# Will this change to a Trainium2 kernel pass its check?

The kernel runs 3 model parts in a row (loftr, wavlm, wan) on the 8 cores of one Trainium2 chip. It is written with Tile and Bass and kept as a source tree under src/, which a build step joins into one file. The check builds it, runs it in the instruction-level simulator with the race detector on, and compares the outputs with a reference. The source before the change passes.

## The change

~~~diff
--- a/src/common/exchange.py
+++ b/src/common/exchange.py
@@ -1,15 +1,26 @@
 from contextlib import ExitStack
 from src.common.direct import send_all
 ALL = [list(range(8))]
+RING = 8
 GATHER, SCATTER, ROWS = "R p f -> S p R f", "R p S f -> S p R f", "R (S p) f -> S (R p) f"
 class Exchange:
     def __init__(self, tc):
-        self.tc, self.last = tc, None
+        self.tc, self.last, self.open, self.taken = tc, None, {}, 0
+    def _settle(self, stream):
+        if stream in self.open:
+            cc, slot, count, sources, _ = self.open.pop(stream)
+            cc.wait_inc(slot, count, acquire_for_writing=sources, block_collective=True)
+    def _take(self, slots, stream):
+        self._settle(stream)
+        self.taken += slots
+        for other in [o for o, sends in self.open.items() if self.taken - sends[-1] > RING]:
+            self._settle(other)
     def _sends(self, pairs, stream=None, **how):
         tc = self.tc
         with ExitStack() as stack:
             if self.last is not None:
                 stack.enter_context(tc.issue_after(self.last))
+            self._take(len(pairs) + 1, stream)
             outs = [dst for dst, _ in pairs]
             cc = stack.enter_context(tc.collective(replica_groups=ALL, shared_outs=outs, sems=len(pairs) + 1, stream=stream))
             *slots, sent = cc.sems
@@ -17,27 +28,30 @@
                 cc.remote_dma_broadcast_einops(dst, src, remote_sem=got, local_sem=sent, **how)
                 for got, (dst, src) in zip(slots, pairs)
             ]
-            own = tc.nc.gpsimd.remote_dma_broadcast_local_sem_inc * len(pairs)
-            cc.wait_inc(sent, own, acquire_for_writing=[src for _, src in pairs], block_collective=True)
             for got, inc, (dst, _) in zip(slots, incs, pairs):
                 cc.wait_inc(got, inc, acquire=[dst])
+            own = tc.nc.gpsimd.remote_dma_broadcast_local_sem_inc * len(pairs)
+            self.open[stream] = (cc, sent, own, [src for _, src in pairs], self.taken - len(pairs) - 1)
             self.last = cc.last_trigger.ins
     def gather(self, *pairs, pattern=GATHER, stream=None):
         self._sends(pairs, stream=stream, repeat=pattern)
     def scatter(self, *pairs, pattern=SCATTER):
         self._sends(pairs, rearrange=pattern)
+    def after(self, arrived):
+        pool = self.tc.nc.gpsimd
+        with self.tc.issue_after(self.last):
+            gate = pool.keepalive_nop([pool.lower_ap(arrived)])
+        self.last = gate.ins
     def direct(self, outs, parcels, targets, stream):
         tc = self.tc
         with ExitStack() as stack:
             if self.last is not None:
                 stack.enter_context(tc.issue_after(self.last))
+            self._take(2, stream)
             cc = stack.enter_context(tc.collective(
                 replica_groups=ALL, shared_outs=outs, sems=2, stream=stream, alternate_barrier_sems=True))
             send_all(tc, cc, parcels, targets, outs)
-    def quiet_gather(self, dst, src, pattern, after):
-        pool = self.tc.nc.gpsimd
-        with self.tc.issue_after(self.last):
-            gate = pool.keepalive_nop([pool.lower_ap(after)])
-        self.last = gate.ins
-        self._sends([(dst, src)], stream="quiet", repeat=pattern)
+    def finish(self):
+        for stream in list(self.open):
+            self._settle(stream)
 
--- a/src/schedule.py
+++ b/src/schedule.py
@@ -18,6 +18,8 @@
     return t[:, :, :, :].rearrange(pattern)
 def flat3(t):
     return t[:, :, :].rearrange("p a b -> p (a b)")
+def to_root(x, dst, src):
+    x.direct([dst[:, :, :]], lambda rank: [(dst[rank, :, :], src[:, :])], lambda rank: [0], "root")
 def run(tc, ins, outs):
     nc = tc.nc
     arena = Arena(nc)
@@ -72,7 +74,8 @@
     wan.cond(h, k, n)
     wan.modulation(h, k, n)
     x.gather((n["n_modg"][:, :].rearrange("p (r c) -> p r c", r=8), n["n_msend"][:, :]), stream="mod")
-    x.quiet_gather(y0_all[:, :, :], l["l_ynat"][:, :], "R p f -> S R p f", w["w_xg1"][:, :, :, :])
+    x.after(w["w_xg1"][:, :, :, :])
+    to_root(x, y0_all, l["l_ynat"])
     with s.block(h, "stream_cq0", gate=w["w_xg1"]):
         wan_loads.square(s, n, ins, "cq", range(0, 2))
     wavlm.feed_forward(h, k, w)
@@ -86,9 +89,9 @@
     wavlm.finish(h, k, w)
     wan.input_norm(h, k, n, w)
     x.gather((flat(n["n_ng"]), flat3(n["n_wn"])))
-    x.quiet_gather(
-        n["n_kv2g"][:, :, :, :, :].rearrange("p t a r c -> p (t a) r c"), flat(n["n_kvs2"], "p t a c -> p (t a) c"),
-        "R p j c -> S p j R c", n["n_ng"][:, :, :, :])
+    x.after(n["n_ng"][:, :, :, :])
+    x.gather((n["n_kv2g"][:, :, :, :, :].rearrange("p t a r c -> p (t a) r c"), flat(n["n_kvs2"], "p t a c -> p (t a) c")),
+             pattern="R p j c -> S p j R c", stream="quiet")
     wan.fold(h, n, range(3, 6))
     wan.keep_warm(h, k, 12)
     with s.block(h, "stream_cq3", gate=n["n_ng"]):
@@ -114,7 +117,8 @@
     with s.block(h, "stream_ffn"):
         wan_loads.feed_forward(s, n, ins)
     x.gather(*((flat(n[f"n_hg{c}"]), flat3(n[f"n_h3{c}"])) for c in range(4)))
-    x.quiet_gather(y1_all[:, :, :], w["w_ynat"][:, :], "R p f -> S R p f", n["n_hg3"][:, :, :, :])
+    x.after(n["n_hg3"][:, :, :, :])
+    to_root(x, y1_all, w["w_ynat"])
     y0 = outs[0]
     gate = nc.sync.keepalive_nop([nc.sync.lower_ap(n["n_hg3"][:, :, :, :])])
     with tc.issue_after(gate.ins):
@@ -125,7 +129,8 @@
     wan.feed_forward(h, k, n)
     x.scatter(*((flat(n[f"n_parts{c}"]), flat(n[f"n_part{c}"])) for c in range(4)))
     wan.finish(h, k, n)
-    x.gather((n["n_yall"][:, :, :], n["n_ynat"][:, :]))
+    x.direct([n["n_yall"][:, :, :]], lambda rank: [(n["n_yall"][:, rank, :], n["n_ynat"][:, :])], lambda rank: [0], "root")
+    x.finish()
     for half in range(2):
         dst = outs[2][:, half * 768 : half * 768 + 768].rearrange("(r p) f -> p r f", p=NA)
         (nc.sync, nc.scalar)[half].dma_start(out=dst, in_=n["n_yall"][half * 64 : half * 64 + 64, :, :])
--- a/src/wan/layer.py
+++ b/src/wan/layer.py
@@ -74,8 +74,7 @@
         qkv.values(h, t)
         h.pe.holds(*_names(t, "ng", "wf", "kq"), k["swap"], *h.bank[0:4], *h.bank[6:8])
         h.act.holds(t["n_v"], *h.bank[6:8])
-        h.pool.holds(*_names(t, "kq", "cs", "t1"))
-        h.dve.holds(*_names(t, "v", "cs", "t1", "t2", "rot"), *h.bank[0:4], *h.bank[6:8])
+        h.dve.holds(*_names(t, "v", "kq", "cs", "t1", "t2", "rot"), *h.bank[0:4], *h.bank[6:8])
 def self_attention(h, k, t):
     with h.section("wan_selfatt"):
         keys, rq = selfatt.scales(h, k, t)
--- a/src/wan/rope.py
+++ b/src/wan/rope.py
@@ -15,16 +15,14 @@
         lane.wait(pe, turned)
         lane.up(copy(t["n_cs"][:, b, :], view))
 def rotate(h, k, t, *, at, n, bank, buffer, free, table=0):
-    nc, pe, dve, pool = h.nc, h.pe, h.dve, h.pool
+    nc, pe, dve = h.nc, h.pe, h.dve
     x = t["n_kq"][:, at : at + n]
     done = pe.up(nc.tensor.matmul(bank[:, 0:n], lhsT=k["swap"][:, :], rhs=x, start=True, stop=True))
     cos, sin = (t["n_cs"][:, i, table : table + n] for i in (0, 1))
     t1, t2 = (t[name][:, buffer, 0:n] for name in ("n_t1", "n_t2"))
-    pool.wait(dve, free)
-    first = pool.up(nc.gpsimd.tensor_tensor(t1, x, cos, ALU.mult))
+    dve.wait(dve, free)
+    nc.vector.tensor_tensor(t1, x, cos, ALU.mult)
     dve.wait(pe, done)
-    dve.wait(dve, free)
     dve.then(nc.vector.tensor_tensor(t2, bank[:, 0:n], sin, ALU.mult))
-    dve.wait(pool, first)
     return dve.up(nc.vector.tensor_tensor(t["n_rot"][:, at : at + n], t1, t2, ALU.add))
 
~~~

## Review

The diff moves the wait on the send semaphore out of _sends and reroutes rotate from gpsimd to vector in src/wan/rope.py. This look, from the diff's hunks in src/schedule.py, is to find out in which order the collectives, gates and blocks are issued around those hunks.

~~~text
$ cat -n src/schedule.py | sed -n '62,141p'
62	    wan.keep_warm(h, k, 10)
63	    wavlm.vector_table(h, k, w)
64	    wavlm.attention(h, k, w, l["l_y"], l["l_y"][:, :, 0:NA])
65	    with s.block(h, "stream_mod", gate=w["w_vn"], small=[s.late]):
66	        wan_loads.late_small(h, s.late, nc.sync, n, ins)
67	        wan_loads.mod_columns(s, n, ins, 0)
68	        wan_loads.mod_columns(s, n, ins, 1)
69	        wavlm_loads.ffn_loads(s, w, ins)
70	        wan_loads.slot_columns(h, s, n, ins)
71	    x.gather(*((flat(w[f"w_xg{c}"]), flat3(w[f"w_nb{c}"])) for c in range(2)))
72	    wan.cond(h, k, n)
73	    wan.modulation(h, k, n)
74	    x.gather((n["n_modg"][:, :].rearrange("p (r c) -> p r c", r=8), n["n_msend"][:, :]), stream="mod")
75	    x.quiet_gather(y0_all[:, :, :], l["l_ynat"][:, :], "R p f -> S R p f", w["w_xg1"][:, :, :, :])
76	    with s.block(h, "stream_cq0", gate=w["w_xg1"]):
77	        wan_loads.square(s, n, ins, "cq", range(0, 2))
78	    wavlm.feed_forward(h, k, w)
79	    x.scatter(*((flat(w[f"w_parts{c}"]), flat(w[f"w_part{c}"])) for c in range(2)))
80	    wan.rope_tables(h, k, n)
81	    wan.spread(h, k, n)
82	    wan.fold(h, n, range(0, 3))
83	    wan.keep_warm(h, k, 8)
84	    with s.block(h, "stream_cq2", gate=w["w_parts1"]):
85	        wan_loads.square(s, n, ins, "cq", range(2, 3))
86	    wavlm.finish(h, k, w)
87	    wan.input_norm(h, k, n, w)
88	    x.gather((flat(n["n_ng"]), flat3(n["n_wn"])))
89	    x.quiet_gather(
90	        n["n_kv2g"][:, :, :, :, :].rearrange("p t a r c -> p (t a) r c"), flat(n["n_kvs2"], "p t a c -> p (t a) c"),
91	        "R p j c -> S p j R c", n["n_ng"][:, :, :, :])
92	    wan.fold(h, n, range(3, 6))
93	    wan.keep_warm(h, k, 12)
94	    with s.block(h, "stream_cq3", gate=n["n_ng"]):
95	        wan_loads.square(s, n, ins, "cq", range(3, 4))
96	        wan_loads.square(s, n, ins, "o", range(0, 1))
97	    wan.queries_keys(h, k, n)
98	    x.gather((n["n_sg"][:, :], n["n_srow"][:, :]), pattern="R p f -> S (R p) f")
99	    wan.values_rope(h, k, n)
100	    wan.keep_warm(h, k, 6, bank=5)
101	    with s.block(h, "stream_co", gate=n["n_sg"]):
102	        wan_loads.square(s, n, ins, "o", range(1, 4))
103	        wan_loads.square(s, n, ins, "co", range(0, 1))
104	    wan.self_attention(h, k, n)
105	    x.scatter((flat(n["n_recv"]), flat(n["n_send"])))
106	    wan.normal_keys(h, k, n)
107	    wan.turn_keys(h, k, n)
108	    wan.keep_warm(h, k, 3)
109	    wan.zeros(h, n)
110	    wavlm.rows_out(h, k, w)
111	    with s.block(h, "stream_last", gate=n["n_recv"]):
112	        wan_loads.square(s, n, ins, "co", range(1, 4))
113	    wan.token_stages(h, k, n, w)
114	    with s.block(h, "stream_ffn"):
115	        wan_loads.feed_forward(s, n, ins)
116	    x.gather(*((flat(n[f"n_hg{c}"]), flat3(n[f"n_h3{c}"])) for c in range(4)))
117	    x.quiet_gather(y1_all[:, :, :], w["w_ynat"][:, :], "R p f -> S R p f", n["n_hg3"][:, :, :, :])
118	    y0 = outs[0]
119	    gate = nc.sync.keepalive_nop([nc.sync.lower_ap(n["n_hg3"][:, :, :, :])])
120	    with tc.issue_after(gate.ins):
121	        nc.sync.dma_start(out=y0[0:512, :].rearrange("(r p) f -> r p f", p=NA), in_=y0_all[:, 0:NA, :])
122	        nc.sync.dma_start(out=y0[512:640, :].rearrange("(r p) f -> r p f", p=NB), in_=y0_all[:, NA:, :])
123	        nc.sync.dma_start(out=outs[1][:, :].rearrange("(r p) f -> r p f", p=NA), in_=y1_all[:, :, :])
124	    wan.keep_warm(h, k, 10)
125	    wan.feed_forward(h, k, n)
126	    x.scatter(*((flat(n[f"n_parts{c}"]), flat(n[f"n_part{c}"])) for c in range(4)))
127	    wan.finish(h, k, n)
128	    x.gather((n["n_yall"][:, :, :], n["n_ynat"][:, :]))
129	    for half in range(2):
130	        dst = outs[2][:, half * 768 : half * 768 + 768].rearrange("(r p) f -> p r f", p=NA)
131	        (nc.sync, nc.scalar)[half].dma_start(out=dst, in_=n["n_yall"][half * 64 : half * 64 + 64, :, :])
~~~

The schedule showed the order: quiet gathers at lines 75, 89 and 117, final gather at 128, and values_rope at 99 before the send at 105. From the import on line 2 of src/common/exchange.py, this look opens send_all: which semaphores does it use, who waits on them, and does a direct send use every rank?

~~~text
$ cat -n src/common/direct.py | sed -n '1,80p'
1	from concourse import mybir
2	from concourse.libnrt import PhysicalAddress, get_dma_mask_from_physical, logical_to_physical_core_id
3	NODE = 128
4	def physical(arm, rank):
5	    return logical_to_physical_core_id(arm.logical - arm.logical % 8 + rank)
6	def engines(arm, src, dst):
7	    return get_dma_mask_from_physical(physical(arm, src), physical(arm, dst))
8	def arrivals(arm, rank, targets):
9	    return sum(bin(engines(arm, s, rank)).count("1") for s in range(8) if rank in targets(s))
10	def send_all(tc, cc, parcels, targets, acquire):
11	    got, sent = cc.sems
12	    for arm in tc.SwitchCoreId([mybir.EngineType.Pool], n=NODE):
13	        rank = arm.logical % 8
14	        count = 0
15	        for to in targets(rank):
16	            pa = PhysicalAddress.from_phys(physical(arm, to), node_id=0)
17	            mask = engines(arm, rank, to)
18	            for dst, src in parcels(rank):
19	                cc.remote_dma(dst, src, remote_sem=got, local_sem=sent, pid=pa.pnc, routing_id=pa.rid, dma_engine_mask=mask)
20	                count += bin(mask).count("1")
21	        if count:
22	            cc.wait_inc(sent, count, acquire_for_writing=[src for _, src in parcels(rank)], block_collective=True)
23	        else:
24	            cc.wait_entry_barrier(synchronizes=acquire)
25	        total = arrivals(arm, rank, targets) * len(parcels(rank))
26	        if total:
27	            cc.wait_inc(got, total, acquire=acquire)
~~~

Lines 10-27 of src/common/direct.py showed the waits on both semaphores inside the arms, each only where its count is not zero; ranks outside targets get no arrival wait. The diff delays the send waits of sources n_kvs2, n_srow, n_msend, n_wn and w_nb; l_ynat and n_ynat go through direct, which waits at once. From those names, where is each placed and written across src/?

~~~text
$ grep -rnE 'l_ynat|kvs2|n_srow|"srow|n_msend|msend|n_wn|"wn|w_nb|"nb|w_ynat|n_ynat|"ynat|"yall|"kq"|n_kq|"t1"|n_t1' src
src/wan/layer.py:17:        h.dve.holds(t["n_msend"], k["vecs2"], h.bank[7])
src/wan/layer.py:60:        h.dve.holds(w["w_y"], w["w_c"], w["w_rs"], t["n_wn"], *h.bank[6:8])
src/wan/layer.py:66:        h.dve.holds(*_names(t, "kq", "bslot"), k["vecs2"], *h.bank[0:6])
src/wan/layer.py:75:        h.pe.holds(*_names(t, "ng", "wf", "kq"), k["swap"], *h.bank[0:4], *h.bank[6:8])
src/wan/layer.py:77:        h.pool.holds(*_names(t, "kq", "cs", "t1"))
src/wan/layer.py:78:        h.dve.holds(*_names(t, "v", "cs", "t1", "t2", "rot"), *h.bank[0:4], *h.bank[6:8])
src/wan/layer.py:116:        h.act.holds(*_names(t, "x2", "y", "ynat"), *h.bank[0:3])
src/wan/close.py:10:        out=t["n_wn"][:, :, :], kt=6, n=N, eps=EPS,
src/wan/close.py:24:    act.up(nc.scalar.copy(t["n_ynat"][:, :], view))
src/wan/crosskv.py:36:        lane.holds(t["n_kvs2"], at=lane.up(copy(t["n_kvs2"][:, tt, :, :], bank[:, 0:384].rearrange("p (a c) -> p a c", a=2))))
src/wan/rope.py:19:    x = t["n_kq"][:, at : at + n]
src/wan/rope.py:22:    t1, t2 = (t[name][:, buffer, 0:n] for name in ("n_t1", "n_t2"))
src/wan/plan.py:19:    ("n_kvs2", [128, 2, 2, 192], BF16, "W1", 18432),
src/wan/plan.py:28:    ("n_msend", [128, 9], F32, "CK", 16160),
src/wan/plan.py:33:    ("n_wn", [128, 6, 64], BF16, "AC", 29888),
src/wan/plan.py:38:    ("n_kq", [128, 1792], BF16, "AC", 0),
src/wan/plan.py:41:    ("n_t1", [128, 2, 512], BF16, "AC", 9216),
src/wan/plan.py:47:    ("n_srow", [1, 1024], BF16, "AC", 25280),
src/wan/plan.py:70:    ("n_ynat", [128, 768], BF16, "AC", 3072),
src/wan/mod.py:21:    dve.up(nc.vector.tensor_tensor(t["n_msend"][:, :], bank[:, 0:9], k["vecs2"][:, B_MOD : B_MOD + 9], ALU.add))
src/wan/qkv.py:42:            t["n_kq"][:, AT[slot] : AT[slot] + n], out, t["n_bslot"][:, slot : slot + 1],
src/wan/qkv.py:46:    act.up(nc.scalar.copy(t["n_srow"][0:1, 0:512], h.bank[4][0:1, :]))
src/wan/qkv.py:47:    act.holds(t["n_srow"], at=act.n)
src/wan/qkv.py:49:    dve.up(nc.vector.tensor_copy(t["n_srow"][0:1, 512:1024], h.bank[5][0:1, :]))
src/wan/qkv.py:50:    dve.holds(t["n_srow"], at=dve.n)
src/wavlm/layer.py:55:        h.act.holds(t["w_ynat"], h.bank[3])
src/wavlm/close.py:29:        act.holds(t[f"w_nb{c}"], at=act.up(nc.scalar.copy(t[f"w_nb{c}"][:, :, :], t["w_n"][:, 3 * c : 3 * c + 3, :])))
src/wavlm/close.py:46:    act.up(nc.scalar.copy(t["w_ynat"][:, :], view))
src/wavlm/plan.py:28:    *((f"w_nb{c}", [128, 3, 64], BF16, "AC", 34496 + 384 * c) for c in range(2)),
src/wavlm/plan.py:36:    ("w_ynat", [64, 768], BF16, "AC", 28352),
src/schedule.py:71:    x.gather(*((flat(w[f"w_xg{c}"]), flat3(w[f"w_nb{c}"])) for c in range(2)))
src/schedule.py:74:    x.gather((n["n_modg"][:, :].rearrange("p (r c) -> p r c", r=8), n["n_msend"][:, :]), stream="mod")
src/schedule.py:75:    x.quiet_gather(y0_all[:, :, :], l["l_ynat"][:, :], "R p f -> S R p f", w["w_xg1"][:, :, :, :])
src/schedule.py:88:    x.gather((flat(n["n_ng"]), flat3(n["n_wn"])))
src/schedule.py:90:        n["n_kv2g"][:, :, :, :, :].rearrange("p t a r c -> p (t a) r c"), flat(n["n_kvs2"], "p t a c -> p (t a) c"),
src/schedule.py:98:    x.gather((n["n_sg"][:, :], n["n_srow"][:, :]), pattern="R p f -> S (R p) f")
src/schedule.py:117:    x.quiet_gather(y1_all[:, :, :], w["w_ynat"][:, :], "R p f -> S R p f", n["n_hg3"][:, :, :, :])
src/schedule.py:128:    x.gather((n["n_yall"][:, :, :], n["n_ynat"][:, :]))
src/loftr/layer.py:84:        h.act.holds(t["l_ynat"], h.bank[1])
src/loftr/close.py:48:    return act.up(nc.scalar.copy(t["l_ynat"][:, :], view))
(41 lines in all)
~~~

The grep placed n_kvs2 at W1 18432 (src/wan/plan.py line 19), n_srow at AC 25280, n_wn at AC 29888, all three with later send waits now. This look reads that plan: which other tiles share those bytes, and which of them are loaded or written before the delayed wait?

~~~text
$ cat -n src/wan/plan.py | sed -n '1,80p'
1	from src.common.arena import BF16, F32
2	ROWS = [
3	    ("n_wmod", [128, 12, 1152], BF16, "W1", 36864),
4	    *((f"n_wo{q}", [128, 3, 1536], BF16, "W1", 9216 * q) for q in range(4)),
5	    *((f"n_wcq{q}", [128, 3, 1536], BF16, "W1", 36864 + 9216 * q) for q in range(4)),
6	    *((f"n_wco{q}", [128, 3, 1536], BF16, "W2", 9216 * q) for q in range(4)),
7	    ("n_wup", [128, 12, 560], BF16, "W1", 0),
8	    ("n_wdown", [112, 5, 1536], BF16, "W1", 13440),
9	    *((f"n_hg{c}", [128, 8, 3, 64], BF16, "W1", 36864 + 3072 * c) for c in range(4)),
10	    *((f"n_part{c}", [128, 8, 3, 64], BF16, "W1", 49152 + 3072 * c) for c in range(4)),
11	    *((f"n_parts{c}", [128, 8, 3, 64], BF16, "W1", 61440 + 3072 * c) for c in range(4)),
12	    ("n_raw", [128, 12, 3, 256], BF16, "W1", 0),
13	    ("n_wckv", [128, 12, 384], BF16, "WM", 18432),
14	    ("n_wf", [128, 6, 6, 128], BF16, "WF", 0),
15	    ("n_mem", [128, 2, 1536], BF16, "W2", 36864),
16	    ("n_memT", [128, 12, 256], BF16, "W2", 27648),
17	    ("n_junk", [128, 1536], BF16, "AC", 33472),
18	    ("n_junk32", [128, 2, 3, 128], F32, "W2", 30720),
19	    ("n_kvs2", [128, 2, 2, 192], BF16, "W1", 18432),
20	    ("n_kv2g", [128, 2, 2, 8, 192], BF16, "WM", 0),
21	    ("n_k2T", [128, 12, 256], BF16, "WM", 12288),
22	    ("n_modg", [128, 72], F32, "CK", 15456),
23	    ("n_mods", [128, 72], F32, "CK", 15744),
24	    ("n_sc", [128, 12], BF16, "CK", 16032),
25	    ("n_mod0", [128, 12], BF16, "CK", 16064),
26	    ("n_bslot", [128, 8], F32, "CK", 16096),
27	    ("n_btmp", [128, 6], F32, "CK", 16320),
28	    ("n_msend", [128, 9], F32, "CK", 16160),
29	    ("n_gg", [128, 12], F32, "CK", 16224),
30	    ("n_r2", [128, 2], F32, "CK", 16288),
31	    ("n_bias", [12, 4, 128], BF16, "CK", 7264),
32	    ("n_bckv", [1, 384], BF16, "CK", 5152),
33	    ("n_wn", [128, 6, 64], BF16, "AC", 29888),
34	    ("n_ng", [128, 8, 6, 64], BF16, "W2", 18432),
35	    ("n_csn", [128, 12, 64], BF16, "W1", 64512),
36	    ("n_dup", [128, 12, 128], BF16, "W2", 24576),
37	    ("n_cs", [128, 2, 768], BF16, "WM", 24576),
38	    ("n_kq", [128, 1792], BF16, "AC", 0),
39	    ("n_rot", [128, 1792], BF16, "AC", 3584),
40	    ("n_sqr", [128, 2, 512], BF16, "AC", 7168),
41	    ("n_t1", [128, 2, 512], BF16, "AC", 9216),
42	    ("n_t2", [128, 2, 512], BF16, "AC", 33472),
43	    ("n_rk", [128, 512], F32, "AC", 11264),
44	    ("n_p", [128, 3, 512], BF16, "AC", 13312),
45	    ("n_v", [128, 4, 256], BF16, "AC", 16384),
46	    ("n_pT", [128, 4, 768], BF16, "WM", 18432),
47	    ("n_srow", [1, 1024], BF16, "AC", 25280),
48	    ("n_sg", [8, 1024], BF16, "AC", 31424),
49	    ("n_neg", [128, 6], F32, "AC", 23296),
50	    ("n_tot", [128, 6], F32, "AC", 23328),
51	    ("n_rq", [128, 6], F32, "AC", 23360),
52	    ("n_send", [128, 8, 2, 64], BF16, "AC", 18432),
53	    ("n_recv", [128, 8, 2, 64], BF16, "AC", 20480),
54	    ("n_mixB", [128, 4, 64], BF16, "AC", 22784),
55	    ("n_x2", [128, 12, 64], F32, "W2", 36864),
56	    ("n_x2b", [128, 12, 64], BF16, "W2", 39936),
57	    ("n_x3", [128, 12, 64], F32, "W2", 41472),
58	    ("n_x3b", [128, 12, 64], BF16, "W2", 44544),
59	    ("n_q2p", [128, 6, 4, 64], BF16, "AC", 0),
60	    ("n_p2", [128, 6, 256], BF16, "AC", 3072),
61	    ("n_pT2", [128, 12, 128], BF16, "AC", 6144),
62	    ("n_cmix", [128, 12, 64], BF16, "AC", 9216),
63	    ("n_c", [128, 12, 64], F32, "AC", 10752),
64	    ("n_sq", [128, 12, 64], BF16, "AC", 13824),
65	    ("n_n", [128, 12, 64], BF16, "AC", 15360),
66	    *((f"n_h3{c}", [128, 3, 64], BF16, "AC", 16896 + 384 * c) for c in range(4)),
67	    ("n_rs", [128, 64], F32, "AC", 22528),
68	    ("n_hid", [112, 5, 512], BF16, "WM", 18432),
69	    ("n_y", [128, 12, 64], BF16, "AC", 0),
70	    ("n_ynat", [128, 768], BF16, "AC", 3072),
71	    ("n_yall", [128, 8, 768], BF16, "WM", 0),
72	]
~~~

Line 19 puts n_kvs2 at W1 18432; line 4 puts n_wo2 there too, and schedule line 102 loads it before the diff can settle stream quiet. w_nb1 ends inside n_junk (AC 33472). This look, following the Arena import and block gates, asks: which code places tiles by offset, opens a block, or writes n_junk?

~~~text
$ grep -rnE 'class Arena|class Streamer|class Stream|def (block|square|holds|put|place|tile|keep_warm|take|load)\b|n_junk"|w_part|"AC", 3[0-9]{4}|"W1", 1[0-9]{4}|n_wo|raw_tile|\.acquire|override|tile_critical|allow_race' src
src/wan/tokens.py:34:    pe.holds(*(t[f"n_wo{q}"] for q in range(4)), t["n_recv"], at=done[1])
src/wan/layer.py:18:def keep_warm(h, k, count, bank=7):
src/wan/crosskv.py:44:        act.then(nc.scalar.activation(t["n_junk"][:, :], _rows(t, tt), ACT.Square, accum_out=t["n_r2"][:, tt : tt + 1]))
src/wan/plan.py:4:    *((f"n_wo{q}", [128, 3, 1536], BF16, "W1", 9216 * q) for q in range(4)),
src/wan/plan.py:8:    ("n_wdown", [112, 5, 1536], BF16, "W1", 13440),
src/wan/plan.py:17:    ("n_junk", [128, 1536], BF16, "AC", 33472),
src/wan/plan.py:19:    ("n_kvs2", [128, 2, 2, 192], BF16, "W1", 18432),
src/wan/plan.py:42:    ("n_t2", [128, 2, 512], BF16, "AC", 33472),
src/wan/plan.py:48:    ("n_sg", [8, 1024], BF16, "AC", 31424),
src/wan/loads.py:38:def square(s, t, ins, name, parts):
src/wavlm/close.py:33:    (done,) = ffn.fold(h, k, parts=[t["w_parts0"], t["w_parts1"]], bias=t["w_bias"][:, 4, :], banks=[bank])
src/wavlm/plan.py:26:    ("w_c", [128, 6, 64], F32, "AC", 31424),
src/wavlm/plan.py:27:    ("w_n", [128, 6, 64], F32, "AC", 32960),
src/wavlm/plan.py:28:    *((f"w_nb{c}", [128, 3, 64], BF16, "AC", 34496 + 384 * c) for c in range(2)),
src/wavlm/plan.py:29:    ("w_hid", [128, 3, 512], BF16, "AC", 35264),
src/wavlm/plan.py:31:    *((f"w_part{c}", [128, 8, 3, 64], BF16, "W2", 6144 + 3072 * c) for c in range(2)),
src/wavlm/plan.py:32:    *((f"w_parts{c}", [128, 8, 3, 64], BF16, "W2", 12288 + 3072 * c) for c in range(2)),
src/schedule.py:79:    x.scatter(*((flat(w[f"w_parts{c}"]), flat(w[f"w_part{c}"])) for c in range(2)))
src/schedule.py:84:    with s.block(h, "stream_cq2", gate=w["w_parts1"]):
src/common/arena.py:11:class Arena:
src/common/arena.py:17:    def place(self, name, shape, dtype, region, offset=0):
src/common/stream.py:4:class Stream:
src/common/stream.py:11:    def block(self, h, name, gate=None, small=()):
src/common/stream.py:18:    def load(self, dst, src, holds, engine=None):
src/common/lanes.py:16:    def holds(self, *tensors, at=None):
src/common/lanes.py:42:        with self.tc.tile_critical(name=name, done=done):
src/common/matmul.py:38:def square(h, *, banks, w, x, bias, pick, ready, n=64):
src/loftr/plan.py:5:    ("l_wq", [128, 6, 768], BF16, "W1", 18432),
src/loftr/plan.py:31:    ("l_x1", [128, 6, 80], F32, "AC", 36864),
src/build.py:158:def load(name):
src/build.py:181:    def place(name):
~~~

w_part0 at W2 6144 shares bytes with n_wco0 (W2 0 to 9216), loaded at schedule line 103, and w_nb ends at 35264, where w_hid begins. The grep pointed to src/common/stream.py for block and load. This look asks: does a load in stream_co declare a tile write that waits on the n_kvs2 send, or only its gate?

~~~text
$ cat -n src/common/stream.py | sed -n '1,50p'
1	from contextlib import contextmanager
2	from src.common.lanes import Lane
3	RING = 12
4	class Stream:
5	    def __init__(self, tc):
6	        self.tc = tc
7	        self.ring = [Lane(tc, tc.nc.sync, f"ring{i}") for i in range(RING)]
8	        self.turn = 0
9	        self.at = {}
10	    @contextmanager
11	    def block(self, h, name, gate=None, small=()):
12	        with h.section(name, [*self.ring, *small]):
13	            if gate is not None:
14	                sp = self.tc.nc.sync
15	                h.sp.up(sp.keepalive_nop([sp.lower_ap(gate[:])]))
16	                h.sp.holds(gate)
17	            yield
18	    def load(self, dst, src, holds, engine=None):
19	        lane = self.ring[self.turn % RING]
20	        self.turn += 1
21	        engine = engine or self.tc.nc.sync
22	        if lane.n:
23	            engine.wait_ge(lane.sem, lane.n)
24	        lane.up(engine.dma_start(out=dst, in_=src), 16)
25	        lane.holds(holds, at=lane.n)
26	        return lane, lane.n
27	    def halves(self, key, dst, w, parts=2):
28	        src = weight_view(w)
29	        kt = src.shape[1]
30	        for i in range(parts):
31	            rows = slice(i * kt // parts, (i + 1) * kt // parts)
32	            self.at[(*key, i)] = self.load(dst[:, rows, :], src[:, rows, :], dst)
33	def weight_view(w):
34	    return w.rearrange("(k p) n -> p k n", p=128)
~~~

The earlier grep also pointed to src/common/lanes.py lines 16 and 42, where holds is defined and tile_critical is entered, and those lines did not show how holds order engines. This look asks: what does a held tensor on a lane wait for on entry to and exit from a section?

~~~text
$ cat -n src/common/lanes.py | sed -n '1,75p'
1	from contextlib import contextmanager
2	LN_EXP, GELU = "natural_log_exp_and_others", "gelu_apprx_tanh_and_others"
3	class Lane:
4	    def __init__(self, tc, engine, name):
5	        self.e, self.sem, self.n, self.held = engine, tc.alloc_semaphore(name), 0, []
6	    def up(self, ins, by=1):
7	        ins.then_inc(self.sem, by)
8	        self.n += by
9	        return self.n
10	    def then(self, ins):
11	        self.wait(self, self.up(ins))
12	        return self.n
13	    def wait(self, lane, count):
14	        if count:
15	            self.e.wait_ge(lane.sem, count)
16	    def holds(self, *tensors, at=None):
17	        self.held.append((at, [t[:] for t in tensors]))
18	class Hands:
19	    def __init__(self, tc):
20	        self.tc, self.nc = tc, tc.nc
21	        nc = tc.nc
22	        self.pe, self.act, self.dve, self.pool = (
23	            Lane(tc, e, n) for e, n in ((nc.tensor, "pe"), (nc.scalar, "act"), (nc.vector, "dve"), (nc.gpsimd, "pool"))
24	        )
25	        self.sp = Lane(tc, nc.sync, "sp")
26	        self.lanes = [self.pe, self.act, self.dve, self.pool, self.sp]
27	        self._me = {}
28	        self.bank = [nc.alloc_psum_tensor(f"bank{i}", [128, 512]) for i in range(8)]
29	    def me(self, engine):
30	        key = str(engine.engine)
31	        if key not in self._me:
32	            self._me[key] = engine.partition_id()
33	        return self._me[key]
34	    def table(self, name):
35	        self.nc.scalar.preload_act_table_set(name)
36	    @contextmanager
37	    def section(self, name, extra=()):
38	        done = {}
39	        lanes = [*self.lanes, *extra]
40	        for lane in lanes:
41	            lane.n, lane.held = 0, []
42	        with self.tc.tile_critical(name=name, done=done):
43	            yield
44	            for lane in lanes:
45	                assert lane.n or not lane.held, f"{name}: {lane.sem} holds tensors but never counts"
46	                if lane.n:
47	                    done[(lane.sem, lane.n)] = []
48	                for at, tensors in lane.held:
49	                    done.setdefault((lane.sem, at or lane.n), []).extend(tensors)
~~~

stream.py lines 18-26 add one wait, on the ring lane's own earlier loads (lines 22-23), and none on a send; lanes.py line 42 leaves section ordering to tile_critical. So line 102's write of n_wo2 over n_kvs2 rests on Tile. This look, from wait_inc and its acquire_for_writing argument in the diff, asks: which library lines define when a remote send's source becomes writable?

~~~text
$ grep -rnE 'acquire_for_writing|block_collective|def wait_inc|def tile_critical|def last_trigger' lib/concourse
(library or docs, not printed)
~~~

The grep pointed to lib/concourse/tile.py lines 629-806 for wait_inc, its writer hold and block_collective, and to open_sends.py line 656 for a check. This look reads wait_inc: what does Tile do to a write of a send's source placed in program order before the wait that names it?

~~~text
$ cat -n lib/concourse/tile.py | sed -n '727,806p'
(library or docs, not printed)
~~~

wait_inc's text showed that, of this core's writes to buffers in acquire_for_writing=, the later ones are held, so n_wo2's load, traced before the settling, gets no hold from it. The earlier grep pointed to open_sends.py line 656. This look reads that file's opening: what does it check or refuse about sources overwritten while sends are open?

~~~text
$ cat -n lib/concourse/open_sends.py | sed -n '1,80p'
(library or docs, not printed)
~~~

The lines read of open_sends.py concern ring resets (REBASE) and did not show a refusal for overwritten sources. The n_kvs2 wait stays open until line 116: 2 slots taken at line 89, then 2, 2 and 5 make 11, over RING 8. This look asks: what do docs/ say orders a remote send's source read for the race detector?

~~~text
$ grep -rnE '([Rr]ace detector|local_sem|happens.before|REBASE).*(source|send|read|queue|order|order|ring)|source.*(overwrit|reused|race)' docs
(library or docs, not printed)
~~~

The matching lines did not show what orders a send's source read. The grep of the library pointed to tile.py lines 607-679, on tokens, local_sem slots and what is never implied. This look asks: is a source's overwrite ordered by anything other than a traced acquire_for_writing wait, such as a later collective on another stream?

~~~text
$ cat -n lib/concourse/tile.py | sed -n '600,679p'
(library or docs, not printed)
~~~

tile.py lines 624-638 showed that, on the same groups, collectives of different streams carry separate tokens and that Tile tracks nothing about a local_sem send's completion; lines 643-644 leave the wait to the kernel. Shared DMA queues are named at line 627 as one other order, and whether the detector credits them is unread. Does the run report n_kvs2 against n_wo2?

## Verdict

1. The change moves each send wait from _sends to _settle: at the stream's next use, once more than RING (8) slots are taken, or in finish.
2. n_kvs2 (src/wan/plan.py line 19) lies at W1 18432, where n_wo2 (line 4, 9216 times 2) begins. Before, Pool executed the wait naming n_kvs2 inside schedule line 89's gather, ahead of the n_wo2 load at line 102.
3. Now stream quiet stays open: 2 slots at line 89, 2 at 98 and 2 at 105 make 6; 5 more at line 116 make 11, so it settles there, after line 102. By tile.py wait_inc, of this core's writes to the sources named, only later ones are held, and lines 636-638 say that a dependency on a local_sem send covers no completion.
4. The n_sg gate of stream_co waits for another stream's arrivals. The n_kv2g marker itself executes nothing; whether a peer's n_srow send still follows the n_kv2g arrivals is open. Whether shared DMA queues count as an order is open.
5. n_wn settles at line 98, n_srow at 105, n_send at 116. w_nb ends at AC 35264, where w_hid begins; n_junk overlaps w_nb, and when crosskv.py line 44 runs is open.
6. In rotate, n_t1 is now written and read on DVE. That is likely closed; n_yall outside rank 0 is open.
7. The n_kvs2 read against the n_wo2 write weighs most: data race.

Forecast: data race.

## The check

~~~text
tile_stack_loftr_wavlm_wan.py: 39 modules, 1993 lines
E   concourse.bass_interp.WorkerRaceCondition: Worker process crashed during simulation: 1 (exit code 1), 2 (exit code 1), 3 (exit code 1), 4 (exit code 1), 5 (exit code 1), 6 (exit code 1), 8 (exit code 1)
E   Worker 1 raised bass_rust.RaceCondition: Single-core race (core 0)
E   WRITE(timed_kernel/n_wo2_186) without proper synchronization with prior op READ(timed_kernel/n_kvs2_217) that updates collective_3_88 to 128, but this WRITE only waited on collective_3_88 >= 112. The prior op reads the source of core 0's remote-DMA group 26: 8 of 8 directions arrived; core 0 semaphore 124: arrival value 34, this WRITE is ordered after 32; core 4 semaphore 124: arrival value 40, this WRITE is ordered after 32; core 2 semaphore 124: arrival value 42, this WRITE is ordered after 32; core 1 semaphore 124: arrival value 40, this WRITE is ordered after 32; core 7 semaphore 124: arrival value 40, this WRITE is ordered after 32; core 3 semaphore 124: arrival value 42, this WRITE is ordered after 32; core 5 semaphore 124: arrival value 42, this WRITE is ordered after 32; core 6 semaphore 124: arrival value 42, this WRITE is ordered after 32 (semaphore values counted in increments since the start of the program). The current op is SDMA packets on HWDGE queue of SP (qSPDynamicHW) engines 0,1,2,3,4,5,6,7,8,9,10,11,12,13,14,15 (#74 on engine 0).
E   Prior Instruction I-3429 :  PL RemoteDMABroadcastHostgenTriggerAnt wait:S[monotonic_249]>=R[Pool_monotonic_249_cnt] out=[dt.bfloat16@timed_kernel/n_kv2g_218_set:[[6144, 128], [1, 6144]]] in=[dt.bfloat16@timed_kernel/n_kvs2_217_set:[[768, 128], [1, 768]]] contiguous_bytes=384 remote_sem=124 remote_sem_name=collective_2_88 local_sem_update=SyncUpdate(sync_type='semaphore', id=125, ant_name='collective_3_88', update_mode='sem-add-imm', update_value=16, update_reg=None) src_stride_d=0 src_stride_i=262144 src_stride_j=384 dst_stride_s=384 dst_stride_i=262144 dst_stride_j=3072 dim_i=128 dim_j=4 dst_shared=False cce=0 cce_dtype=0 replica_group_size=8 port_peer_only=False  layer=timed_kernel
E   Current Instruction I-3643 :  SP DMACopy wait:S[DMAHOSTGEN3_88]>=32 out=[dt.bfloat16@timed_kernel/n_wo2_186_set:[[4608, 128], [1536, 3], [1, 1536]]] in=[dt.bfloat16@wan_w_o_set+1179648:[[1536, 128], [196608, 3], [1, 1536]]] queue=qSPDynamicHW mode=Copy oob_is_err=True cce_op=AluOpType.bypass single_packet=False ant_dge_precooked=True  update:S[ring1]+=16 layer=timed_kernel
E   Prior READ AP: PhysicalAccessPattern(ap=[[768, 128], [192, 4], [1, 192]], offset=0, dtype=dt.bfloat16, dynamic_ap_info=None, memref='timed_kernel/n_kvs2_217', memsetref='timed_kernel/n_kvs2_217_set', shape_register=None, bass_ap=None)
E   Current WRITE AP: PhysicalAccessPattern(ap=[[4608, 128], [1536, 3], [1, 1536]], offset=0, dtype=dt.bfloat16, dynamic_ap_info=None, memref='timed_kernel/n_wo2_186', memsetref='timed_kernel/n_wo2_186_set', shape_register=None, bass_ap=None)
E   Shadow view of prior READ:1524
E   Shadow view of current WRITE:1702
E   Prior Instruction Traceback:
E     File "test_sim_stack_loftr_wavlm_wan.py", line 1161, in test_tile_stack_loftr_wavlm_wan
E       _rtest()
E     File "test_sim_stack_loftr_wavlm_wan.py", line 867, in test_tile_stack_loftr_wavlm_wan
E       _ret = tile_stack_loftr_wavlm_wan_kernel(tc, ins, outs)
E     File "src/main.py:19, in tile_stack_loftr_wavlm_wan_kernel
E       schedule__run(tc, ins, outs)
E     File "src/schedule.py:93, in schedule__run
E       x.gather((n["n_kv2g"][:, :, :, :, :].rearrange("p t a r c -> p (t a) r c"), schedule__flat(n["n_kvs2"], "p t a c -> p (t a) c")),
E     File "src/common/exchange.py:37, in gather
E       self._sends(pairs, stream=stream, repeat=pattern)
E     File "src/common/exchange.py:28, in _sends
E       cc.remote_dma_broadcast_einops(dst, src, remote_sem=got, local_sem=sent, **how)
E     File "concourse/tile.py", line 989, in remote_dma_broadcast_einops
E     File "concourse/bass.py", line 830, in remote_dma_broadcast_einops
E   Current Instruction Traceback:
E     File "test_sim_stack_loftr_wavlm_wan.py", line 1161, in test_tile_stack_loftr_wavlm_wan
E       _rtest()
E     File "test_sim_stack_loftr_wavlm_wan.py", line 867, in test_tile_stack_loftr_wavlm_wan
E       _ret = tile_stack_loftr_wavlm_wan_kernel(tc, ins, outs)
E     File "src/main.py:19, in tile_stack_loftr_wavlm_wan_kernel
E       schedule__run(tc, ins, outs)
E     File "src/schedule.py:105, in schedule__run
E       wan_loads__square(s, n, ins, "o", range(1, 4))
E     File "src/wan/loads.py:41, in wan_loads__square
E       s.load(t[f"n_w{name}{q}"][:, :, :], src[:, 3 * q : 3 * q + 3, :], t[f"n_w{name}{q}"])
E     File "src/common/stream.py:24, in load
E       lane.up(engine.dma_start(out=dst, in_=src), 16)
E   caused by RuntimeError: in instruction I-3643: OpDebugInfo(OpDebugInfoData { op_name: None, tensorizer_id: None, filename: Some("tile_stack_loftr_wavlm_wan.py"), lineno: Some(189), bass_funcname: Some("common_stream__Stream.load"), kernel_name: Some("test_tile_stack_loftr_wavlm_wan:timed_kernel"), 
E   (The other workers' errors are in this exception's `raised`, and on stderr.)
1 failed
~~~

## Finding the cause

The run answered yes: the write of n_wo2 lacks order with the send's read of n_kvs2, which raises collective_3_88 to 128 while the write waited for 112. This look reads the changed src/schedule.py around lines 93 and 105: between which lines can the settling of stream quiet stand before the n_wo2 load?

~~~text
$ cat -n src/schedule.py | sed -n '86,136p'
86	    wan.keep_warm(h, k, 8)
87	    with s.block(h, "stream_cq2", gate=w["w_parts1"]):
88	        wan_loads.square(s, n, ins, "cq", range(2, 3))
89	    wavlm.finish(h, k, w)
90	    wan.input_norm(h, k, n, w)
91	    x.gather((flat(n["n_ng"]), flat3(n["n_wn"])))
92	    x.after(n["n_ng"][:, :, :, :])
93	    x.gather((n["n_kv2g"][:, :, :, :, :].rearrange("p t a r c -> p (t a) r c"), flat(n["n_kvs2"], "p t a c -> p (t a) c")),
94	             pattern="R p j c -> S p j R c", stream="quiet")
95	    wan.fold(h, n, range(3, 6))
96	    wan.keep_warm(h, k, 12)
97	    with s.block(h, "stream_cq3", gate=n["n_ng"]):
98	        wan_loads.square(s, n, ins, "cq", range(3, 4))
99	        wan_loads.square(s, n, ins, "o", range(0, 1))
100	    wan.queries_keys(h, k, n)
101	    x.gather((n["n_sg"][:, :], n["n_srow"][:, :]), pattern="R p f -> S (R p) f")
102	    wan.values_rope(h, k, n)
103	    wan.keep_warm(h, k, 6, bank=5)
104	    with s.block(h, "stream_co", gate=n["n_sg"]):
105	        wan_loads.square(s, n, ins, "o", range(1, 4))
106	        wan_loads.square(s, n, ins, "co", range(0, 1))
107	    wan.self_attention(h, k, n)
108	    x.scatter((flat(n["n_recv"]), flat(n["n_send"])))
109	    wan.normal_keys(h, k, n)
110	    wan.turn_keys(h, k, n)
111	    wan.keep_warm(h, k, 3)
112	    wan.zeros(h, n)
113	    wavlm.rows_out(h, k, w)
114	    with s.block(h, "stream_last", gate=n["n_recv"]):
115	        wan_loads.square(s, n, ins, "co", range(1, 4))
116	    wan.token_stages(h, k, n, w)
117	    with s.block(h, "stream_ffn"):
118	        wan_loads.feed_forward(s, n, ins)
119	    x.gather(*((flat(n[f"n_hg{c}"]), flat3(n[f"n_h3{c}"])) for c in range(4)))
120	    x.after(n["n_hg3"][:, :, :, :])
121	    to_root(x, y1_all, w["w_ynat"])
122	    y0 = outs[0]
123	    gate = nc.sync.keepalive_nop([nc.sync.lower_ap(n["n_hg3"][:, :, :, :])])
124	    with tc.issue_after(gate.ins):
125	        nc.sync.dma_start(out=y0[0:512, :].rearrange("(r p) f -> r p f", p=NA), in_=y0_all[:, 0:NA, :])
126	        nc.sync.dma_start(out=y0[512:640, :].rearrange("(r p) f -> r p f", p=NB), in_=y0_all[:, NA:, :])
127	        nc.sync.dma_start(out=outs[1][:, :].rearrange("(r p) f -> r p f", p=NA), in_=y1_all[:, :, :])
128	    wan.keep_warm(h, k, 10)
129	    wan.feed_forward(h, k, n)
130	    x.scatter(*((flat(n[f"n_parts{c}"]), flat(n[f"n_part{c}"])) for c in range(4)))
131	    wan.finish(h, k, n)
132	    x.direct([n["n_yall"][:, :, :]], lambda rank: [(n["n_yall"][:, rank, :], n["n_ynat"][:, :])], lambda rank: [0], "root")
133	    x.finish()
134	    for half in range(2):
135	        dst = outs[2][:, half * 768 : half * 768 + 768].rearrange("(r p) f -> p r f", p=NA)
136	        (nc.sync, nc.scalar)[half].dma_start(out=dst, in_=n["n_yall"][half * 64 : half * 64 + 64, :, :])
~~~

The changed src/common/exchange.py holds _settle, _take and finish, known so far from the diff. Its lines as they now stand decide how a caller can settle one stream early. This look asks: is _settle safe to call twice for one stream, and is there a public name for it already?

~~~text
$ cat -n src/common/exchange.py | sed -n '1,57p'
1	from contextlib import ExitStack
2	from src.common.direct import send_all
3	ALL = [list(range(8))]
4	RING = 8
5	GATHER, SCATTER, ROWS = "R p f -> S p R f", "R p S f -> S p R f", "R (S p) f -> S (R p) f"
6	class Exchange:
7	    def __init__(self, tc):
8	        self.tc, self.last, self.open, self.taken = tc, None, {}, 0
9	    def _settle(self, stream):
10	        if stream in self.open:
11	            cc, slot, count, sources, _ = self.open.pop(stream)
12	            cc.wait_inc(slot, count, acquire_for_writing=sources, block_collective=True)
13	    def _take(self, slots, stream):
14	        self._settle(stream)
15	        self.taken += slots
16	        for other in [o for o, sends in self.open.items() if self.taken - sends[-1] > RING]:
17	            self._settle(other)
18	    def _sends(self, pairs, stream=None, **how):
19	        tc = self.tc
20	        with ExitStack() as stack:
21	            if self.last is not None:
22	                stack.enter_context(tc.issue_after(self.last))
23	            self._take(len(pairs) + 1, stream)
24	            outs = [dst for dst, _ in pairs]
25	            cc = stack.enter_context(tc.collective(replica_groups=ALL, shared_outs=outs, sems=len(pairs) + 1, stream=stream))
26	            *slots, sent = cc.sems
27	            incs = [
28	                cc.remote_dma_broadcast_einops(dst, src, remote_sem=got, local_sem=sent, **how)
29	                for got, (dst, src) in zip(slots, pairs)
30	            ]
31	            for got, inc, (dst, _) in zip(slots, incs, pairs):
32	                cc.wait_inc(got, inc, acquire=[dst])
33	            own = tc.nc.gpsimd.remote_dma_broadcast_local_sem_inc * len(pairs)
34	            self.open[stream] = (cc, sent, own, [src for _, src in pairs], self.taken - len(pairs) - 1)
35	            self.last = cc.last_trigger.ins
36	    def gather(self, *pairs, pattern=GATHER, stream=None):
37	        self._sends(pairs, stream=stream, repeat=pattern)
38	    def scatter(self, *pairs, pattern=SCATTER):
39	        self._sends(pairs, rearrange=pattern)
40	    def after(self, arrived):
41	        pool = self.tc.nc.gpsimd
42	        with self.tc.issue_after(self.last):
43	            gate = pool.keepalive_nop([pool.lower_ap(arrived)])
44	        self.last = gate.ins
45	    def direct(self, outs, parcels, targets, stream):
46	        tc = self.tc
47	        with ExitStack() as stack:
48	            if self.last is not None:
49	                stack.enter_context(tc.issue_after(self.last))
50	            self._take(2, stream)
51	            cc = stack.enter_context(tc.collective(
52	                replica_groups=ALL, shared_outs=outs, sems=2, stream=stream, alternate_barrier_sems=True))
53	            send_all(tc, cc, parcels, targets, outs)
54	    def finish(self):
55	        for stream in list(self.open):
56	            self._settle(stream)
~~~

Line 10 of exchange.py showed that _settle checks self.open, so a second call for one stream does nothing; finish settles every open stream and takes no names. Line 104 of schedule.py opens stream_co. This patch is to find out: does settling stream quiet just ahead of that block order the n_wo2 write behind the n_kvs2 read?

The message names the write of n_wo2 at src/schedule.py line 105 against the read of n_kvs2 by the gather at line 93. Both lie at W1 18432 (src/wan/plan.py lines 4 and 19). That gather's completion raises collective_3_88 to 128, and the write waited only for 112. The old _sends executed the wait naming n_kvs2 inside the gather. The change removed it and keeps it in self.open (exchange.py line 34). _take settles stream quiet when the slots taken since exceed RING, 8: 2 at line 93, 2 at 101, 2 at 108 give 6, and 5 at 119 give 11. The settling is thus traced at line 119, after line 105, and wait_inc holds later writes, so it cannot hold this one.

~~~diff
--- a/src/common/exchange.py
+++ b/src/common/exchange.py
@@ -51,7 +51,7 @@
             cc = stack.enter_context(tc.collective(
                 replica_groups=ALL, shared_outs=outs, sems=2, stream=stream, alternate_barrier_sems=True))
             send_all(tc, cc, parcels, targets, outs)
-    def finish(self):
-        for stream in list(self.open):
+    def finish(self, *streams):
+        for stream in streams or list(self.open):
             self._settle(stream)
 
--- a/src/schedule.py
+++ b/src/schedule.py
@@ -101,6 +101,7 @@
     x.gather((n["n_sg"][:, :], n["n_srow"][:, :]), pattern="R p f -> S (R p) f")
     wan.values_rope(h, k, n)
     wan.keep_warm(h, k, 6, bank=5)
+    x.finish("quiet")
     with s.block(h, "stream_co", gate=n["n_sg"]):
         wan_loads.square(s, n, ins, "o", range(1, 4))
         wan_loads.square(s, n, ins, "co", range(0, 1))
~~~

The race between n_wo2 and n_kvs2 should go away, because Pool's wait for the send count is traced ahead of the load. The check likely passes; the parts left open include n_yall outside rank 0 and the overlap of w_nb with n_junk.

~~~text
tile_stack_loftr_wavlm_wan.py: 39 modules, 1994 lines
E   concourse.bass_interp.WorkerFailure: Worker process crashed during simulation: 2 (exit code 1), 3 (exit code 1), 4 (exit code 1), 5 (exit code 1), 6 (exit code 1), 7 (exit code 1), 8 (exit code 1)
E   Worker 2 raised bass_rust.NonfiniteError: y0_all has 393216 nan elements, 100%
E   caused by RuntimeError: in instruction I-4859: OpDebugInfo(OpDebugInfoData { op_name: None, tensorizer_id: None, filename: Some("tile_stack_loftr_wavlm_wan.py"), lineno: Some(1963), bass_funcname: Some("schedule__run"), kernel_name: Some("test_tile_stack_loftr_wavlm_wan:timed_kernel"), 
E   (The other workers' errors are in this exception's `raised`, and on stderr.)
1 failed
~~~

The race is no longer reported; Worker 2 now reports 393216 NaN elements, 100%, in y0_all, as rank 1 receives nothing from to_root. The source allocation of y0_all and its readers decide the cure. From those names, this look asks: where are y0_all, y1_all and n_yall placed, and who zeroes or writes them?

~~~text
$ grep -rnE 'y0_all|y1_all|n_yall|def zeros|zeros\(|memset|\.direct\(|to_root|"root"|outs\[|partition_id|SwitchCoreId|tc\.If' src
src/wan/layer.py:85:def zeros(h, t):
src/wan/layer.py:87:        h.pool.up(h.nc.gpsimd.memset(t["n_q2p"][:, :, 1:3, :], 0.0))
src/wan/plan.py:71:    ("n_yall", [128, 8, 768], BF16, "WM", 0),
src/wavlm/layer.py:19:def zeros(h, k, t):
src/wavlm/layer.py:21:        h.nc.gpsimd.memset(k["rows2"][:, :], 0.0)
src/wavlm/layer.py:22:        h.pool.up(h.nc.gpsimd.memset(t["w_qbd"][:, :, :, :], 0.0))
src/wavlm/exchange.py:11:    x.direct([kg[:, :, :, :], vn[:, :, :]], parcels, targets, "window")
src/schedule.py:21:def to_root(x, dst, src):
src/schedule.py:22:    x.direct([dst[:, :, :]], lambda rank: [(dst[rank, :, :], src[:, :])], lambda rank: [0], "root")
src/schedule.py:35:    y0_all = nc.dram_tensor("y0_all", [8, 80, 768], BF16)
src/schedule.py:36:    y1_all = nc.dram_tensor("y1_all", [8, 64, 768], BF16)
src/schedule.py:42:    wavlm.zeros(h, k, w)
src/schedule.py:78:    to_root(x, y0_all, l["l_ynat"])
src/schedule.py:113:    wan.zeros(h, n)
src/schedule.py:122:    to_root(x, y1_all, w["w_ynat"])
src/schedule.py:123:    y0 = outs[0]
src/schedule.py:126:        nc.sync.dma_start(out=y0[0:512, :].rearrange("(r p) f -> r p f", p=NA), in_=y0_all[:, 0:NA, :])
src/schedule.py:127:        nc.sync.dma_start(out=y0[512:640, :].rearrange("(r p) f -> r p f", p=NB), in_=y0_all[:, NA:, :])
src/schedule.py:128:        nc.sync.dma_start(out=outs[1][:, :].rearrange("(r p) f -> r p f", p=NA), in_=y1_all[:, :, :])
src/schedule.py:133:    x.direct([n["n_yall"][:, :, :]], lambda rank: [(n["n_yall"][:, rank, :], n["n_ynat"][:, :])], lambda rank: [0], "root")
src/schedule.py:136:        dst = outs[2][:, half * 768 : half * 768 + 768].rearrange("(r p) f -> p r f", p=NA)
src/schedule.py:137:        (nc.sync, nc.scalar)[half].dma_start(out=dst, in_=n["n_yall"][half * 64 : half * 64 + 64, :, :])
src/common/lanes.py:32:            self._me[key] = engine.partition_id()
src/common/consts.py:27:    t = np.zeros((128, TABLE), np.float32)
src/common/consts.py:45:    t = np.zeros((8, 128, PER_CORE), np.float32)
src/common/consts.py:51:    return h.dve.up(h.nc.vector.memset(k["ones"][:, :], 1.0))
src/common/consts.py:62:    e.memset(k["cols"][:, 0:1], 1.0)
src/common/consts.py:63:    e.memset(k["cols"][:, 1:2], 0.5)
src/common/direct.py:12:    for arm in tc.SwitchCoreId([mybir.EngineType.Pool], n=NODE):
src/loftr/layer.py:11:        nc.gpsimd.memset(t["l_qa"][:, :, :], 0.0)
src/loftr/layer.py:12:        nc.gpsimd.memset(t["l_qb"][:, :, :], 0.0)
src/loftr/layer.py:13:        nc.gpsimd.memset(t["l_sm"][:, :, 80:128], 0.0)
src/loftr/layer.py:14:        zeroed = h.pool.up(nc.gpsimd.memset(t["l_v1"][:, :, :], 1.0))
~~~

Lines 35 and 36 of schedule.py allocate both in DRAM; to_root writes them on rank 0, yet the loads at 126-128 run with no rank guard, as does n_yall's at 137. Whether ranks other than 0 owe outputs decides the cure. This look asks: what does check.log show of the other workers' errors and of the output comparison?

~~~text
$ grep -rnE 'raised |nan elements|Nonfinite|assert_|expected|rank|core 0|outputs?_|allclose|_rtest|def ' check.log
17:RuntimeError: in instruction I-4859: OpDebugInfo(OpDebugInfoData { op_name: None, tensorizer_id: None, filename: Some("tile_stack_loftr_wavlm_wan.py"), lineno: Some(1963), bass_funcname: Some("schedule__run"), kernel_name: Some("test_tile_stack_loftr_wavlm_wan:timed_kernel"), ant_t
33:bass_rust.NonfiniteError: y0_all has 393216 nan elements, 100%
35:RuntimeError: in instruction I-4859: OpDebugInfo(OpDebugInfoData { op_name: None, tensorizer_id: None, filename: Some("tile_stack_loftr_wavlm_wan.py"), lineno: Some(1963), bass_funcname: Some("schedule__run"), kernel_name: Some("test_tile_stack_loftr_wavlm_wan:timed_kernel"), ant_t
51:bass_rust.NonfiniteError: y0_all has 393216 nan elements, 100%
53:RuntimeError: in instruction I-4859: OpDebugInfo(OpDebugInfoData { op_name: None, tensorizer_id: None, filename: Some("tile_stack_loftr_wavlm_wan.py"), lineno: Some(1963), bass_funcname: Some("schedule__run"), kernel_name: Some("test_tile_stack_loftr_wavlm_wan:timed_kernel"), ant_t
69:bass_rust.NonfiniteError: y0_all has 393216 nan elements, 100%
71:RuntimeError: in instruction I-4859: OpDebugInfo(OpDebugInfoData { op_name: None, tensorizer_id: None, filename: Some("tile_stack_loftr_wavlm_wan.py"), lineno: Some(1963), bass_funcname: Some("schedule__run"), kernel_name: Some("test_tile_stack_loftr_wavlm_wan:timed_kernel"), ant_t
87:bass_rust.NonfiniteError: y0_all has 393216 nan elements, 100%
89:RuntimeError: in instruction I-4859: OpDebugInfo(OpDebugInfoData { op_name: None, tensorizer_id: None, filename: Some("tile_stack_loftr_wavlm_wan.py"), lineno: Some(1963), bass_funcname: Some("schedule__run"), kernel_name: Some("test_tile_stack_loftr_wavlm_wan:timed_kernel"), ant_t
105:bass_rust.NonfiniteError: y0_all has 393216 nan elements, 100%
107:RuntimeError: in instruction I-4859: OpDebugInfo(OpDebugInfoData { op_name: None, tensorizer_id: None, filename: Some("tile_stack_loftr_wavlm_wan.py"), lineno: Some(1963), bass_funcname: Some("schedule__run"), kernel_name: Some("test_tile_stack_loftr_wavlm_wan:timed_kernel"), ant_
123:bass_rust.NonfiniteError: y0_all has 393216 nan elements, 100%
125:RuntimeError: in instruction I-4859: OpDebugInfo(OpDebugInfoData { op_name: None, tensorizer_id: None, filename: Some("tile_stack_loftr_wavlm_wan.py"), lineno: Some(1963), bass_funcname: Some("schedule__run"), kernel_name: Some("test_tile_stack_loftr_wavlm_wan:timed_kernel"), ant_
141:bass_rust.NonfiniteError: y0_all has 393216 nan elements, 100%
156:E   Worker 2 raised bass_rust.NonfiniteError: y0_all has 393216 nan elements, 100%
[cut]
~~~

The comparison is made against the reference, which the printed lines of src/ do not show. reference.py is the file that defines what the kernel owes. This look asks: does reference.py say on which ranks the three outputs must hold the result, or whether rank 0 alone counts?

~~~text
$ cat -n reference.py | sed -n '1,80p'
1	"""3 layers in a row; each one after the first takes a block of the output before it, and every output is returned.
2	1. LoFTR-style linear attention on 640 positions.
3	2. One WavLM-base layer on 512 positions.
4	3. One Wan2.1-1.3B layer on 512 positions, attending to 256 source positions.
5	"""
6	import jax
7	import jax.numpy as jnp
8	kernel_name = 'stack_loftr_wavlm_wan'
9	
10	def _draw(key, shape, scale, shift):
11	    return (shift + scale * jax.random.normal(key, shape, jnp.float32)).astype(jnp.bfloat16)
12	
13	def _angles(first, count, width, base):
14	    steps = base ** (-jnp.arange(0, width, 2, dtype=jnp.float32) / width)
15	    return jnp.arange(first, first + count, dtype=jnp.float32)[:, None] * steps[None, :]
16	
17	def setup_inputs():
18	    ks = jax.random.split(jax.random.key(0), 67)
19	    return {'loftr_x': _draw(ks[0], (640, 768), 1.0, 0.0), 'loftr_g_a': _draw(ks[1], (768,), 0.1, 1.0), 'loftr_b_a': _draw(ks[2], (768,), 0.1, 0.0), 'loftr_w_q': _draw(ks[3], (768, 768), 0.036084, 0.0), 'loftr_b_q': _draw(ks[4], (768,), 0.1, 0.0), 'loftr_w_k': _draw(ks[5], (768, 768), 0.036084, 0.0), 'loftr_b_k': _draw(ks[6], (768,), 0.1, 0.0), 'loftr_w_v': _draw(ks[7], (768, 768), 0.036084, 0.0), 'loftr_b_v': _draw(ks[8], (768,), 0.1, 0.0), 'loftr_w_o': _draw(ks[9], (768, 768), 0.216506, 0.0), 'loftr_b_o': _draw(ks[10], (768,), 0.1, 0.0), 'loftr_g_m': _draw(ks[11], (768,), 0.1, 1.0), 'loftr_b_m': _draw(ks[12], (768,), 0.1, 0.0), 'loftr_w_mup': _draw(ks[13], (768, 1536), 0.036084, 0.0), 'loftr_b_mup': _draw(ks[14], (1536,), 0.1, 0.0), 'loftr_w_mdown': _draw(ks[15], (1536, 768), 0.025516, 0.0), 'loftr_b_mdown': _draw(ks[16], (768,), 0.1, 0.0), 'wavlm_w_q': _draw(ks[19], (768, 768), 0.0
20	
21	def _ln(v, gain, bias, eps):
22	    c = v - jnp.mean(v, axis=-1, keepdims=True)
23	    return c * jax.lax.rsqrt(jnp.mean(c * c, axis=-1, keepdims=True) + eps) * gain + bias
24	
25	def _rms(v, gain, eps):
26	    return v * jax.lax.rsqrt(jnp.mean(v * v, axis=-1, keepdims=True) + eps) * gain
27	
28	def _turn_wan(v, cos, sin):
29	    n = cos.shape[-1]
30	    even, odd, rest = (v[..., 0:2 * n:2].copy(), v[..., 1:2 * n:2].copy(), v[..., 2 * n:].copy())
31	    both = jnp.stack([even * cos - odd * sin, odd * cos + even * sin], axis=-1)
32	    return jnp.concatenate([both.reshape(*v.shape[:-1], 2 * n), rest], axis=-1)
33	
34	def _loftr(x, g_a, b_a, w_q, b_q, w_k, b_k, w_v, b_v, w_o, b_o, g_m, b_m, w_mup, b_mup, w_mdown, b_mdown):
35	    x, g_a, b_a, w_q, b_q, w_k, b_k, w_v, b_v, w_o, b_o, g_m, b_m, w_mup, b_mup, w_mdown, b_mdown = (a.astype(jnp.float32) for a in (x, g_a, b_a, w_q, b_q, w_k, b_k, w_v, b_v, w_o, b_o, g_m, b_m, w_mup, b_mup, w_mdown, b_mdown))
36	    h = _ln(x, g_a, b_a, 1e-05)
37	    q = (jax.nn.elu(h @ w_q + b_q) + 1.0).reshape(640, 12, 64)
38	    k = (jax.nn.elu(h @ w_k + b_k) + 1.0).reshape(640, 12, 64)
39	    val = (h @ w_v + b_v).reshape(640, 12, 64)
40	    s = jnp.tril(jnp.einsum('the,rhe->htr', q, k))
41	    mix = jnp.einsum('htr,rhe->the', s, val) / (jnp.sum(s, axis=-1).T[:, :, None] + 1e-06)
42	    x = x + mix.reshape(640, 768) @ w_o + b_o
43	    h = _ln(x, g_m, b_m, 1e-05)
44	    pre = h @ w_mup + b_mup
45	    hid = jax.nn.gelu(pre, approximate=True)
46	    y = hid @ w_mdown + b_mdown
47	    x = x + y
48	    return x.astype(jnp.bfloat16)
49	
50	def _wavlm(x, w_q, b_q, w_k, b_k, w_v, b_v, pos_bias, w_o, b_o, g_a, b_a, w_up, b_up, w_down, b_down, g_m, b_m):
51	    x, w_q, b_q, w_k, b_k, w_v, b_v, pos_bias, w_o, b_o, g_a, b_a, w_up, b_up, w_down, b_down, g_m, b_m = (a.astype(jnp.float32) for a in (x, w_q, b_q, w_k, b_k, w_v, b_v, pos_bias, w_o, b_o, g_a, b_a, w_up, b_up, w_down, b_down, g_m, b_m))
52	    q = (x @ w_q + b_q).reshape(512, 12, 1, 64)
53	    k = (x @ w_k + b_k).reshape(512, 12, 64)
54	    val = (x @ w_v + b_v).reshape(512, 12, 64)
55	    s = jnp.einsum('tkge,rke->kgtr', q, k) * 0.125
56	    s = s + pos_bias[:, jnp.arange(512)[None, :] - jnp.arange(512)[:, None] + 511].reshape(12, 1, 512, 512)
57	    gap = jnp.arange(512)[:, None] - jnp.arange(512)[None, :]
58	    s = jnp.where(jnp.arange(512)[:, None] // 256 == jnp.arange(512)[None, :] // 256, s, -jnp.inf)
59	    mix = jnp.einsum('kgtr,rke->tkge', jax.nn.softmax(s, axis=-1), val).reshape(512, 768)
60	    y = mix @ w_o + b_o
61	    x = _ln(x + y, g_a, b_a, 1e-05)
62	    pre = x @ w_up + b_up
63	    hid = jax.nn.gelu(pre, approximate=True)
64	    y = hid @ w_down + b_down
65	    x = _ln(x + y, g_m, b_m, 1e-05)
66	    return x.astype(jnp.bfloat16)
67	
68	def _wan(x, mem, cond, w_mod, b_mod, w_q, b_q, w_k, b_k, w_v, b_v, g_qn, g_kn, w_o, b_o, w_cq, b_cq, w_ck, b_ck, w_cv, b_cv, g_cqn, g_ckn, w_co, b_co, w_up, b_up, w_down, b_down, cos, sin):
69	    x, mem, cond, w_mod, b_mod, w_q, b_q, w_k, b_k, w_v, b_v, g_qn, g_kn, w_o, b_o, w_cq, b_cq, w_ck, b_ck, w_cv, b_cv, g_cqn, g_ckn, w_co, b_co, w_up, b_up, w_down, b_down, cos, sin = (a.astype(jnp.float32) for a in (x, mem, cond, w_mod, b_mod, w_q, b_q, w_k, b_k, w_v, b_v, g_qn, g_kn, w_o, b_o, w_cq, b_cq, w_ck, b_ck, w_cv, b_cv, g_cqn, g_ckn, w_co, b_co, w_up, b_up, w_down, b_down, cos, sin))
70	    mod = (jax.nn.silu(cond) @ w_mod + b_mod).reshape(6, 1536)
71	    h = _ln(x, 1.0 + mod[1], mod[0], 1e-06)
72	    q = (h @ w_q + b_q).reshape(512, 12, 1, 128)
73	    k = (h @ w_k + b_k).reshape(512, 12, 128)
74	    val = (h @ w_v + b_v).reshape(512, 12, 128)
75	    q = _rms(q.reshape(512, -1), g_qn, 1e-06).reshape(q.shape)
76	    k = _rms(k.reshape(512, -1), g_kn, 1e-06).reshape(k.shape)
77	    q = _turn_wan(q, cos[:, None, None, :], sin[:, None, None, :])
78	    k = _turn_wan(k, cos[:, None, :], sin[:, None, :])
79	    s = jnp.einsum('tkge,rke->kgtr', q, k) * 0.088388348
80	    mix = jnp.einsum('kgtr,rke->tkge', jax.nn.softmax(s, axis=-1), val).reshape(512, 1536)
~~~

check.log showed the y0_all NaN error repeated and no comparison; reference.py's first 80 lines give global arrays, no rank. Sending to rank 0 alone is sound only if other ranks' outputs are not compared. From the bass_interp module that the error names, this look asks: which lines there compare outputs, and for which cores?

~~~text
$ grep -rnE '(assert_outs|expected_out|assert_close|assert_allclose|compare_out|check_out|expected_outs|output_tensors?).*|require_finite|skip_nan|core_outs|per_core_out' lib/concourse
(library or docs, not printed)
~~~

Those lines showed finite checks and output checks but not which cores are compared, so that stays open, and delivery to every rank is the safe choice. This patch asks: does the check accept all three outputs once every rank receives y0_all, y1_all and n_yall again?

The message says that y0_all on Worker 2, core 1, holds 393216 NaN elements, 100%. y0_all is in DRAM (src/schedule.py line 35). The change's to_root (lines 21-22) sends it to target 0 only, and src/common/direct.py lines 25-27 await no arrival for a rank outside targets. The loads at lines 126-128 run on every rank without a guard, so rank 1 reads DRAM that nothing filled. The old quiet_gather broadcast to each rank. Lines 122 and 133 have the same fault for y1_all and n_yall, though the run stopped before it could report them. The hunks that put to_root and x.direct in place of the gathers set it off.

~~~diff
--- a/src/schedule.py
+++ b/src/schedule.py
@@ -18,8 +18,9 @@
     return t[:, :, :, :].rearrange(pattern)
 def flat3(t):
     return t[:, :, :].rearrange("p a b -> p (a b)")
-def to_root(x, dst, src):
-    x.direct([dst[:, :, :]], lambda rank: [(dst[rank, :, :], src[:, :])], lambda rank: [0], "root")
+def to_all(x, dst, src):
+    x.gather((dst[:, :, :], src[:, :]), pattern="R p f -> S R p f", stream="quiet")
+    x.finish("quiet")
 def run(tc, ins, outs):
     nc = tc.nc
     arena = Arena(nc)
@@ -75,7 +76,7 @@
     wan.modulation(h, k, n)
     x.gather((n["n_modg"][:, :].rearrange("p (r c) -> p r c", r=8), n["n_msend"][:, :]), stream="mod")
     x.after(w["w_xg1"][:, :, :, :])
-    to_root(x, y0_all, l["l_ynat"])
+    to_all(x, y0_all, l["l_ynat"])
     with s.block(h, "stream_cq0", gate=w["w_xg1"]):
         wan_loads.square(s, n, ins, "cq", range(0, 2))
     wavlm.feed_forward(h, k, w)
@@ -119,7 +120,7 @@
         wan_loads.feed_forward(s, n, ins)
     x.gather(*((flat(n[f"n_hg{c}"]), flat3(n[f"n_h3{c}"])) for c in range(4)))
     x.after(n["n_hg3"][:, :, :, :])
-    to_root(x, y1_all, w["w_ynat"])
+    to_all(x, y1_all, w["w_ynat"])
     y0 = outs[0]
     gate = nc.sync.keepalive_nop([nc.sync.lower_ap(n["n_hg3"][:, :, :, :])])
     with tc.issue_after(gate.ins):
@@ -130,7 +131,7 @@
     wan.feed_forward(h, k, n)
     x.scatter(*((flat(n[f"n_parts{c}"]), flat(n[f"n_part{c}"])) for c in range(4)))
     wan.finish(h, k, n)
-    x.direct([n["n_yall"][:, :, :]], lambda rank: [(n["n_yall"][:, rank, :], n["n_ynat"][:, :])], lambda rank: [0], "root")
+    x.gather((n["n_yall"][:, :, :], n["n_ynat"][:, :]))
     x.finish()
     for half in range(2):
         dst = outs[2][:, half * 768 : half * 768 + 768].rearrange("(r p) f -> p r f", p=NA)
~~~

The NaN in y0_all should go away on every rank, since each receives all eight parts, and y1_all and n_yall should be filled likewise. The check likely passes; a new race from a still delayed source wait is the remaining risk.

~~~text
tile_stack_loftr_wavlm_wan.py: 39 modules, 1995 lines
Relative error of output 0 in the simulator: 3.018e-03
Relative error of output 1 in the simulator: 8.437e-03
Relative error of output 2 in the simulator: 8.072e-03
1 passed
~~~

The fix was run again with one part left out at a time (lines of the changed kernel):
- src/common/exchange.py:54: needed; without it: E   TypeError: common_exchange__Exchange.finish() takes 1 positional argument but 2 were given
- src/schedule.py:21: needed; without it: E   NameError: name 'to_all' is not defined
- src/schedule.py:78: needed; without it: E   NameError: name 'to_root' is not defined
- src/schedule.py:104: needed; without it: E   concourse.bass_interp.WorkerRaceCondition: Worker process crashed during simulation: 1 (exit code 1), 2 (exit code 1), 3 (exit code 1), 4 (exit code 1), 5 (exit code 1), 6 (exit code 1), 7 (exit c
- src/schedule.py:121: needed; without it: E   NameError: name 'to_root' is not defined
- src/schedule.py:132: needed; without it: E   concourse.bass_interp.WorkerFailure: Worker process crashed during simulation: 2 (exit code 1), 3 (exit code 1), 4 (exit code 1), 5 (exit code 1), 6 (exit code 1), 7 (exit code 1), 8 (exit code 1)

## Why

In src/wan/plan.py, n_kvs2 and n_wo2 both start at W1 18432. The change moved the wait naming n_kvs2 out of its gather to src/schedule.py line 119, after the n_wo2 load at line 105. The first run reported RaceCondition: the send's read raises collective_3_88 to 128, the write waited for 112. With x.finish("quiet") traced before stream_co that report was gone; the passing version without it gave a WorkerRaceCondition again.

The first patch slipped by expecting a pass while to_root stayed: y0_all went to rank 0 alone, yet every rank loads it, and Worker 2 reported NaN. The runs do not isolate the y0_all and y1_all parts; without the n_yall part, workers 2 to 8 failed.

Traced after the n_wo2 load, the wait for n_kvs2's send left a reported race; traced before it, none between these two was reported.

Read before the verdict: src/schedule.py:62-141, src/common/direct.py:1-80, src/wan/plan.py:1-80, src/common/stream.py:1-50, src/common/lanes.py:1-75, lib/concourse/tile.py:727-806, lib/concourse/open_sends.py:1-80, lib/concourse/tile.py:600-679.
